# Will this change to a Trainium2 kernel pass its check?

The kernel runs 3 model parts in a row (stable3, qwenmoe, mobilellm) on the 8 cores of one Trainium2 chip. It is written with Tile and Bass and kept as a source tree under src/, which a build step joins into one file. The check builds it, runs it in the instruction-level simulator with the race detector on, and compares the outputs with a reference. The source before the change passes.

## The change

~~~diff
--- a/src/common/consts.py
+++ b/src/common/consts.py
@@ -12,6 +12,7 @@
     Buf("c.dull", (512,), BF, "setup", "end"),
     Buf("c.who", (4,), F32, "setup", "end"),
     Buf("c.eps", (1,), F32, "setup", "end"),
+    Buf("probe", (1,), F32, "setup", "end"),
 ]
 BANKS = [Bank(f"warm{b}", b, (512,)) for b in (1, 5, 7)]
 def who_table():
--- a/src/common/exchange.py
+++ b/src/common/exchange.py
@@ -25,6 +25,15 @@
         self.arrivals[name] = self.handle.wait_inc(sem, n, acquire=[dest[:]], block_collective=route.alone)
         self.cx.stream.advance()
         return dest
+    def probe(self, name):
+        cx, (i, _) = self.cx, self.routes[name]
+        if not hasattr(cx, "probe_sem"):
+            cx.probe_sem = cx.tc.alloc_semaphore("probe")
+            cx.probe_tile = cx.arena.sb("probe")
+        with cx.tc.tile_critical(done={(cx.probe_sem, 1): [cx.probe_tile]}, name=f"probe {name}"):
+            for v in range(2, 17, 2):
+                cx.nc.gpsimd.wait_ge(self.handle.sems[i].sem, v)
+            cx.nc.gpsimd.memset(cx.probe_tile[:], 0.0).then_inc(cx.probe_sem, 1)
 def fold_rows(cx, name, slots, mine, banks, spans, first=True):
     rows = cx.rows_of[banks[0][:].shape[0]]
     groups = [
--- a/src/schedule.py
+++ b/src/schedule.py
@@ -60,15 +60,15 @@
     ("s.gateup", s_gateup.gateup, tables.log_exp),
     ("s.downa", partial(s_output.send, part="a")),
     ("s.downb", partial(s_output.send, part="b")),
-    ("x1a", partial(s_output.share, part="a")),
-    ("x1b", partial(s_output.share, part="b")),
+    ("x1a", lambda cx: cx.exchange.probe("x1a.slots"), partial(s_output.share, part="a")),
+    ("x1b", lambda cx: cx.exchange.probe("x1b.slots"), partial(s_output.share, part="b"), lambda cx: cx.exchange.probe("x1b")),
     ("prepare", q_norm.prepare, m_prepare.gains, m_prepare.angles, m_prepare.rope_matrix, m_prepare.picks, consts.spreads, m_output.pick,
      s_output.pick_spread, s_output.keep_warm),
     ("q.norm", q_norm.norm, q_gateup.first),
     ("q.factors", q_norm.factors, tables.silu),
     ("q.gateup", q_gateup.pipeline, tables.log_exp),
     ("q.downa", q_down.down_a),
-    ("x2", q_output.share),
+    ("x2", q_output.share, lambda cx: cx.exchange.probe("x2")),
     ("m.keys", m_prepare.start_keys, m_prepare.keys),
     ("x2.take", q_output.take),
     ("m.qkv", m_qkv.tokens, m_qkv.project),
@@ -88,7 +88,7 @@
     ("q.downb", q_down.finish_b),
     ("y1", q_output.send_rest),
     ("m.down", m_mlp.down),
-    ("m.out", m_output.share),
+    ("m.out", m_output.share, lambda cx: cx.exchange.probe("y1.slots"), lambda cx: cx.exchange.probe("y2.slots")),
     ("y1.sum", q_output.sum_rest),
     ("x1c", s_output.share_c),
     ("m.sum", m_output.total),
~~~

## Review

The change adds a probe method to src/common/exchange.py that waits on route semaphores at 2, 4, up to 16 from gpsimd. This read asks how the exchange allocates routes, handles and semaphores, and how a wait is placed.

~~~text
$ cat -n src/common/exchange.py | sed -n '1,70p'
1	from src.common.base import BF, GROUPS, P, Buf
2	from src.common.folds import G
3	from src.common.lines import pump
4	WORDS = {
5	    "scatter rows": dict(rearrange="R (S p) f -> S (R p) f"),
6	    "gather rows": dict(repeat="R p f -> S (R p) f"),
7	    "gather spread": dict(repeat="R (g p) f -> S (R p) (g f)", sizes=dict(g=G)),
8	}
9	class Route:
10	    def __init__(self, name, kind, shape, alone=False, parts=P):
11	        self.name, self.kind, self.shape, self.alone, self.parts = name, kind, shape, alone, parts
12	    def buffer(self):
13	        return Buf(self.name, self.shape, BF, "setup", "end", self.parts)
14	class Exchange:
15	    def __init__(self, cx, stack, routes):
16	        self.cx, self.routes = cx, {r.name: (i, r) for i, r in enumerate(routes)}
17	        self.dests, self.arrivals = {r.name: cx.arena.sb(r.name) for r in routes}, {}
18	        self.handle = stack.enter_context(
19	            cx.tc.collective(replica_groups=GROUPS, shared_outs=[d[:] for d in self.dests.values()], sems=len(routes))
20	        )
21	    def send(self, name, source):
22	        i, route = self.routes[name]
23	        dest, sem = self.dests[name], self.handle.sems[i]
24	        n = self.handle.remote_dma_broadcast_einops(dest[:], source, remote_sem=sem, **WORDS[route.kind])
25	        self.arrivals[name] = self.handle.wait_inc(sem, n, acquire=[dest[:]], block_collective=route.alone)
26	        self.cx.stream.advance()
27	        return dest
28	def fold_rows(cx, name, slots, mine, banks, spans, first=True):
29	    rows = cx.rows_of[banks[0][:].shape[0]]
30	    groups = [
31	        ([(bank[:], rows[:], slots[:, span], first, True)], bank, [[(mine, mine[:, span], bank[:])]])
32	        for bank, span in zip(banks, spans)
33	    ]
34	    pump(cx, name, groups, [slots, rows])
~~~

Those lines show one semaphore per route, a broadcast incrementing it, and wait_inc called with that semaphore, n and dest in acquire. Hazards to look at are a cleared or never reached count, a critical block that blocks gpsimd, and the placement of "probe". This search over src asks which routes exist, with which kinds and shapes, which sends use each route, and which of them are blocking.

~~~text
$ grep -rnE 'Route\(|exchange|GROUPS|Exchange\(|tc\.collective|tile_critical|alloc_semaphore|wait_ge' src
src/qwenmoe/output.py:10:    cx.x2_slots = cx.exchange.send("x2", rows[:])
src/qwenmoe/output.py:21:    cx.y1_slots = cx.exchange.send("y1.slots", cx.q_part[:].rearrange("p j t -> p (j t)"))
src/qwenmoe/output.py:26:    cx.y1 = cx.exchange.send("y1", mine[:])[:].rearrange("p (j t) -> p j t", t=T)
src/qwenmoe/plan.py:2:from src.common.exchange import Route
src/qwenmoe/plan.py:25:    Route("x2", "scatter rows", (NEXT,), alone=True, parts=T),
src/qwenmoe/plan.py:26:    Route("y1.slots", "scatter rows", (J * T,)),
src/qwenmoe/plan.py:27:    Route("y1", "gather spread", (J * T,)),
src/stable3/output.py:1:from src.common.exchange import fold_rows
src/stable3/output.py:10:    cx.x1_slots[part] = cx.exchange.send(f"x1{part}.slots", mine[:])
src/stable3/output.py:19:    cx.x1[part] = cx.exchange.send(f"x1{part}", mine[:])
src/stable3/output.py:26:    cx.x1["c"] = cx.exchange.send("x1c", mine[:])
src/stable3/plan.py:2:from src.common.exchange import Route
src/stable3/plan.py:24:    *[Route(f"x1{p}.slots", "scatter rows", (hi - lo,), parts=T) for p, (lo, hi) in PARTS.items()],
src/stable3/plan.py:25:    *[Route(f"x1{p}", "gather rows", (1024,), parts=T) for p in "ab"],
src/stable3/plan.py:26:    Route("x1c", "gather spread", (512,), parts=T),
src/mobilellm/config.py:6:GROUPS, SLOTS = 9, 6
src/mobilellm/output.py:7:    cx.y2_slots = cx.exchange.send("y2.slots", cx.m_part[:])
src/mobilellm/output.py:11:    cx.y2 = cx.exchange.send("y2", mine[:])
src/mobilellm/plan.py:2:from src.common.exchange import Route
src/mobilellm/plan.py:5:from src.mobilellm.config import COUPLES, D, E, GROUPS, HEAD, HID, J, KV, M, OWN, Q, ROWS, S, SLOTS, T
src/mobilellm/plan.py:31:    Buf("m.pT", (SLOTS, GROUPS, 12), BF, "m.weights", "m.values"),
src/mobilellm/plan.py:48:    Route("x3.slots", "gather rows", (D,), parts=96),
src/mobilellm/plan.py:49:    Route("y2.slots", "scatter rows", (D,), parts=T),
src/mobilellm/plan.py:50:    Route("y2", "gather spread", (D,), parts=T),
src/mobilellm/plan.py:90:    yield Load("m.keys", (SLOTS * E,), pieces(128, [0, 4, GROUPS], _cache("k")))
src/mobilellm/plan.py:96:    yield Load("m.vals", (SLOTS * E,), pieces(128, [0, 4, GROUPS], _cache("v")))
src/mobilellm/attend.py:3:from src.mobilellm.config import COUPLES, E, GROUPS, ROWS, S, SLOTS
src/mobilellm/attend.py:35:        for q in range(GROUPS):
src/mobilellm/attend.py:37:            first, last = i == 0 and q == 0, i == SLOTS - 2 and q == GROUPS - 1
src/mobilellm/oproj.py:20:    cx.x3_slots = cx.exchange.send("x3.slots", mine[:])
src/schedule.py:5:from src.common.exchange import Exchange
src/schedule.py:52:def open_exchange(cx):
src/schedule.py:53:    cx.exchange = Exchange(cx, cx.stack, ROUTES)
src/schedule.py:58:    ("setup", tables.log_exp, open_exchange, s_norm.load, consts.setup, start_stream),
src/common/base.py:9:GROUPS = [list(range(CORES))]
src/common/lines.py:9:        engine.wait_ge(self.sem, value)
src/common/lines.py:14:            cx.line_sems = {n: cx.tc.alloc_semaphore(f"line_{n}") for n in ("pe", "act", "dve")}
src/common/lines.py:17:        self.guard = self.cx.tc.tile_critical(done=self.done, name=self.name)
src/common/stream.py:23:        self.sems = [cx.tc.alloc_semaphore(f"stream{i}") for i in range(SEMS)]
src/common/stream.py:31:            if load.hold and load.hold not in self.cx.exchange.arrivals:
(44 lines in all)
~~~

Open hazards are the count reached per route and the order of the probe against the sends on Pool. The search pointed to src/schedule.py lines 52 to 58 for the exchange. This read asks where in the traced order each probe stands against its send and against what follows.

~~~text
$ cat -n src/schedule.py | sed -n '18,97p'
18	from src.qwenmoe import gateup as q_gateup
19	from src.qwenmoe import norm as q_norm
20	from src.qwenmoe import output as q_output
21	from src.qwenmoe import plan as q_plan
22	from src.stable3 import config as s_config
23	from src.stable3 import gateup as s_gateup
24	from src.stable3 import norm as s_norm
25	from src.stable3 import output as s_output
26	from src.stable3 import plan as s_plan
27	class Context:
28	    def __init__(self, tc, ins, outs):
29	        self.tc, self.nc, self.ins, self.outs = tc, tc.nc, ins, outs
30	def loads():
31	    yield from s_plan.gate_up_loads()
32	    yield from s_plan.down_loads("a")
33	    yield from s_plan.down_loads("b")
34	    yield from q_plan.gate_up_loads()
35	    yield from q_plan.down_loads("a", range(4))
36	    yield from m_plan.key_loads()
37	    yield from m_plan.qkv_loads()
38	    yield from q_plan.down_loads("b", [0])
39	    yield from m_plan.value_loads()
40	    yield from m_plan.out_loads()
41	    yield from m_plan.mlp_loads()
42	    yield from s_plan.down_loads("c")
43	    yield from q_plan.down_loads("b", [1, 2, 3])
44	HOLDS = {}
45	assert {s_config.EPS, q_config.EPS, m_config.EPS} == {consts.EPS}
46	def start_stream(cx):
47	    every = list(loads())
48	    for load in every:
49	        load.hold = HOLDS.get(load.name)
50	    cx.x1_slots, cx.x1 = {}, {}
51	    cx.stream = Stream(cx, every, {"s.up0": (s_norm.gb,), "s.up4": (q_norm.load, m_prepare.load)})
52	def open_exchange(cx):
53	    cx.exchange = Exchange(cx, cx.stack, ROUTES)
54	ROUTES = [*s_plan.ROUTES, *q_plan.ROUTES, *m_plan.ROUTES]
55	BUFFERS = [*consts.BUFFERS, *s_plan.BUFFERS, *q_plan.BUFFERS, *m_plan.BUFFERS, *(r.buffer() for r in ROUTES)]
56	BANKS = [*consts.BANKS, *s_plan.BANKS, *q_plan.BANKS, *m_plan.BANKS]
57	SCHEDULE = (
58	    ("setup", tables.log_exp, open_exchange, s_norm.load, consts.setup, start_stream),
59	    ("s.norm", partial(warm, count=80), s_norm.norm, tables.silu, consts.identify, s_norm.pick),
60	    ("s.gateup", s_gateup.gateup, tables.log_exp),
61	    ("s.downa", partial(s_output.send, part="a")),
62	    ("s.downb", partial(s_output.send, part="b")),
63	    ("x1a", partial(s_output.share, part="a")),
64	    ("x1b", partial(s_output.share, part="b")),
65	    ("prepare", q_norm.prepare, m_prepare.gains, m_prepare.angles, m_prepare.rope_matrix, m_prepare.picks, consts.spreads, m_output.pick,
66	     s_output.pick_spread, s_output.keep_warm),
67	    ("q.norm", q_norm.norm, q_gateup.first),
68	    ("q.factors", q_norm.factors, tables.silu),
69	    ("q.gateup", q_gateup.pipeline, tables.log_exp),
70	    ("q.downa", q_down.down_a),
71	    ("x2", q_output.share),
72	    ("m.keys", m_prepare.start_keys, m_prepare.keys),
73	    ("x2.take", q_output.take),
74	    ("m.qkv", m_qkv.tokens, m_qkv.project),
75	    ("m.rotate", m_qkv.rotate),
76	    ("m.newvals", m_qkv.new_values),
77	    ("m.scores", m_attend.scores),
78	    ("m.softmax", m_attend.softmax_rows, partial(q_down.down_b, e=0)),
79	    ("m.weights", m_attend.weights),
80	    ("m.values", m_attend.values),
81	    ("m.oproj", m_oproj.oproj),
82	    ("x3", m_oproj.share),
83	    ("s.downc", partial(s_output.send, part="c")),
84	    ("q.downb1", partial(q_down.down_b, e=1)),
85	    ("x3.take", m_oproj.take),
86	    ("m.mlp", partial(q_down.down_b, e=2), m_mlp.norm, tables.silu),
87	    ("m.gateup", m_mlp.gateup),
88	    ("q.downb", q_down.finish_b),
89	    ("y1", q_output.send_rest),
90	    ("m.down", m_mlp.down),
91	    ("m.out", m_output.share),
92	    ("y1.sum", q_output.sum_rest),
93	    ("x1c", s_output.share_c),
94	    ("m.sum", m_output.total),
95	    ("y1.rows", s_output.store, q_output.rows),
96	    ("m.rows", m_output.store),
97	    ("end",),
~~~

schedule.py showed every step of the order. A further hazard is that waits at 2 to 14 can be met by increments of different peers. This search asks which text in docs describes the race rules for semaphores.

~~~text
$ grep -rnE '[Ss]emaphore race|race detector|ambiguous|different increments|which increment|intermediate (value|count)|partial (count|wait)|tile_critical.*done|done=' docs
(library or docs, not printed)
~~~

The docs search pointed to programming-models/02-tile.md lines 118 to 160 for critical sections with done. This read asks how such a section is ordered, and which values and semaphores it must list.

~~~text
$ cat -n docs/trainium-docs/programming-models/02-tile.md | sed -n '112,178p'
(library or docs, not printed)
~~~

02-tile.md line 177, item 10, warns that with no added dependency or barrier a section with done can run ahead of earlier ordinary code that a wait in its body needs. This read asks whether the step runner bars movement between steps.

~~~text
$ cat -n src/schedule.py | sed -n '94,150p'
94	    ("m.sum", m_output.total),
95	    ("y1.rows", s_output.store, q_output.rows),
96	    ("m.rows", m_output.store),
97	    ("end",),
98	)
99	def run(tc, ins, outs):
100	    cx = Context(tc, ins, outs)
101	    with ExitStack() as cx.stack:
102	        cx.arena = Arena(tc, cx.stack, BUFFERS, BANKS, [stage for stage, *_ in SCHEDULE])
103	        cx.stack.enter_context(tc.manual_schedule())
104	        for _, *parts in SCHEDULE:
105	            for part in parts:
106	                part(cx)
~~~

schedule.py line 103 showed manual_schedule over the whole trace. Whether manual_schedule keeps Pool in trace order is still open. This search asks whether docs tell how the simulator judges a wait that unordered increments from several sources can meet.

~~~text
$ grep -rnE 'race.{0,80}(semaphore|increment)|(semaphore|increment).{0,80}(race detector|reports a race|raises)|unordered (increment|inc)|concurrent inc|different (engines|sources|producers).{0,40}(increment|semaphore)' docs
(library or docs, not printed)
~~~

The search did not state the simulator's judgement. The docs search before it had pointed to engines/05-dma-engines.md line 152, on intermediate values. This read asks what it says follows from such a wait, and whether it names a report.

~~~text
$ cat -n docs/trainium-docs/engines/05-dma-engines.md | sed -n '143,160p'
(library or docs, not printed)
~~~

This read of src/common/base.py, whose line 9 sets GROUPS, asks how Buf and Arena place the new probe tile, and what CORES is.

~~~text
$ cat -n src/common/base.py | sed -n '1,80p'
1	from concourse import mybir
2	BF = mybir.dt.bfloat16
3	F32 = mybir.dt.float32
4	ALU = mybir.AluOpType
5	ACT = mybir.ActivationFunctionType
6	AX = mybir.AxisListType
7	P = 128
8	CORES = 8
9	GROUPS = [list(range(CORES))]
10	SIZE = {BF: 2, F32: 4}
11	class Buf:
12	    def __init__(self, name, shape, dtype, born, dies, parts=P):
13	        self.name, self.shape, self.dtype, self.born, self.dies, self.parts = name, tuple(shape), dtype, born, dies, parts
14	    @property
15	    def bytes(self):
16	        n = SIZE[self.dtype]
17	        for d in self.shape:
18	            n *= d
19	        return -(-n // 32) * 32
20	class Bank:
21	    def __init__(self, name, bank, shape, dtype=F32, parts=P):
22	        self.name, self.bank, self.shape, self.dtype, self.parts = name, bank, tuple(shape), dtype, parts
~~~

This search asks whether docs say manual_schedule keeps trace order on an engine, which decides if a probe can precede its send, and what one broadcast adds.

~~~text
$ grep -rnE 'manual_schedule|remote.{0,60}(16|two|2 per)|broadcast.{0,60}(adds|increments)' docs/trainium-docs/programming-models/02-tile.md
(library or docs, not printed)
~~~

02-tile.md line 184 showed that manual_schedule without engines= keeps the issue order of every engine as written; 05-dma line 152 named no report; base.py set CORES to 8 and rounds probe to 32 bytes, but holds no Arena. This search asks for the Arena's limits and which functions hold the sends.

~~~text
$ grep -rnE 'class Arena|def (sb|ps|place|fits|send|share|share_c|total|send_rest)\b|SBUF|LIMIT|[Ll]imit|alloc_sbuf|capacity|192|196608|212|sb_bytes|highest|\.born|\.dies' src
src/qwenmoe/output.py:6:def share(cx):
src/qwenmoe/output.py:20:def send_rest(cx):
src/qwenmoe/output.py:29:    def place(i, n, bank):
src/stable3/output.py:8:def send(cx, part):
src/stable3/output.py:11:def share(cx, part):
src/stable3/output.py:22:def share_c(cx):
src/mobilellm/config.py:4:B, KV, G, E, S = 12, 3, 3, 64, 192
src/mobilellm/output.py:6:def share(cx):
src/mobilellm/output.py:8:def total(cx):
src/mobilellm/qkv.py:13:    name, lo, hi = [*[("q", 128 * i, 128 * i + 128) for i in range(4)], ("k", 0, 128), ("v", 0, 128), ("q", 512, 576), ("k", 128, 192), ("v", 128, 192)][m]
src/mobilellm/qkv.py:49:    nc.tensor.transpose(vbank[:, 128:192], cx.m_qkv[:64, 8], cx.eye[:64, :64])
src/mobilellm/oproj.py:16:def share(cx):
src/common/base.py:13:        self.name, self.shape, self.dtype, self.born, self.dies, self.parts = name, tuple(shape), dtype, born, dies, parts
src/common/arena.py:16:    for b in sorted(buffers, key=lambda b: (b.dies != stages[-1], at[b.born], -b.bytes, b.name)):
src/common/arena.py:17:        lo, hi = at[b.born], at[b.dies]
src/common/arena.py:21:        assert options, f"SBUF plan: no room for {b.name}"
src/common/arena.py:25:class Arena:
src/common/arena.py:37:    def sb(self, name):
src/common/arena.py:42:    def ps(self, name):
src/common/stream.py:26:    def fits(self, start, size):
src/common/exchange.py:21:    def send(self, name, source):
src/build.py:181:    def place(name):
~~~

The search listed s_output, q_output and m_output functions that hold the sends, and src/common/arena.py line 21 with its assertion, but not the space left, the per-peer count or the detector's rule. These stay open. Open question for the check: does the detector reject a wait at 2 that any of the unordered peers' increments can meet?

## Verdict

1. The change adds Pool waits at 2, 4, up to 16 on six route semaphores, a memset, and a buffer of 32 bytes on each of 128 partitions (base.py lines 7, 12 and 15 to 19).
2. Before, send took its count n from the broadcast and passed it to wait_inc (exchange.py lines 24 and 25).
3. Order: 02-tile.md line 177 warns that with no added dependency or barrier a section with done can run ahead of earlier ordinary code that a wait in its body needs. schedule.py line 103 opens manual_schedule without engines=, and by 02-tile.md line 184 each engine then issues in written order inside that region. Each probe follows its send in SCHEDULE, so no cycle shows in those lines.
4. Total: the per-peer count was not printed. Base.py sets eight cores, so 16 is likely two per core; a smaller total would hang. Open, small weight.
5. Memory: arena.py line 21 asserts room. The room left was not read. Open, small weight.
6. The done count uses probe_sem, listed with the tile; 02-tile.md line 157 counts it across sections. The route semaphores are not listed; the broadcast on exchange.py line 24 takes them as remote_sem.
7. Main risk: on one route, the eight cores' increments have no order among themselves. A wait at 2 to 14 can be met by any of them, and later increments are not ordered with that wait. 05-dma line 152 says, of the 16 engine increments of one DMA, that a count short of 16 leaves open which data is there. The detector's rule was not found, so this is open, and likely reported as a semaphore race.

Forecast: semaphore race.

## The check

~~~text
tile_stack_stable3_qwenmoe_mobilellm.py: 39 modules, 1361 lines
E   concourse.bass_interp.WorkerRaceCondition: Worker process crashed during simulation: 3 (exit code 1), 5 (exit code 1)
E   Worker 3 raised bass_rust.SemaphoreRace: core 4 (I-940) increments semaphore 101:collective_0_88 from 2 to 4 and is ordered neither after Pool (I-1022)'s wait for it >= 2 nor after core 2 (I-940) (incremented it to 2), which that wait counted: on hardware it may land first and be what that wait saw instead.
E   (The other workers' errors are in this exception's `raised`, and on stderr.)
1 failed
~~~

## Finding the cause

The check answered the question: Worker 3 raised SemaphoreRace, since core 4's I-940 raises semaphore 101 and is ordered neither after Pool I-1022's wait for 2 nor after core 2's I-940, which that wait counted. This search of check.log asks whether other workers name other semaphores, counts or totals, such as a step to 16.

~~~text
$ grep -rnE 'SemaphoreRace|increments semaphore|collective_0|to 16|>= 1[46]|total' check.log
29:bass_rust.SemaphoreRace: Pool (I-1022) waits for semaphore $101 collective_0_88 >= 2, which can be met by core 2 (I-940) (incremented it to 2) and also by core 4 (I-940) (incremented it to 4): on hardware the wait may pass after either.
45:bass_rust.SemaphoreRace: core 4 (I-940) increments semaphore 101:collective_0_88 from 2 to 4 and is ordered neither after Pool (I-1022)'s wait for it >= 2 nor after core 2 (I-940) (incremented it to 2), which that wait counted: on hardware it may land first and be what that wait saw instead.
60:E   Worker 3 raised bass_rust.SemaphoreRace: core 4 (I-940) increments semaphore 101:collective_0_88 from 2 to 4 and is ordered neither after Pool (I-1022)'s wait for it >= 2 nor after core 2 (I-940) (incremented it to 2), which that wait counted: on hardware it may land first and be what that wait saw instead.
~~~

This search asks where src uses the value n that send gets from the broadcast, since a full-count wait in the probe needs that number at its call.

~~~text
$ grep -rnE 'arrivals|\.probe|handle\.|range\(2, 17' src
src/schedule.py:63:    ("x1a", lambda cx: cx.exchange.probe("x1a.slots"), partial(s_output.share, part="a")),
src/schedule.py:64:    ("x1b", lambda cx: cx.exchange.probe("x1b.slots"), partial(s_output.share, part="b"), lambda cx: cx.exchange.probe("x1b")),
src/schedule.py:71:    ("x2", q_output.share, lambda cx: cx.exchange.probe("x2")),
src/schedule.py:91:    ("m.out", m_output.share, lambda cx: cx.exchange.probe("y1.slots"), lambda cx: cx.exchange.probe("y2.slots")),
src/common/stream.py:31:            if load.hold and load.hold not in self.cx.exchange.arrivals:
src/common/stream.py:53:            after(cx, section, cx.exchange.arrivals[load.hold], "the exchange has the DMA engines to itself")
src/common/exchange.py:17:        self.dests, self.arrivals = {r.name: cx.arena.sb(r.name) for r in routes}, {}
src/common/exchange.py:23:        dest, sem = self.dests[name], self.handle.sems[i]
src/common/exchange.py:24:        n = self.handle.remote_dma_broadcast_einops(dest[:], source, remote_sem=sem, **WORDS[route.kind])
src/common/exchange.py:25:        self.arrivals[name] = self.handle.wait_inc(sem, n, acquire=[dest[:]], block_collective=route.alone)
src/common/exchange.py:31:            cx.probe_sem = cx.tc.alloc_semaphore("probe")
src/common/exchange.py:32:            cx.probe_tile = cx.arena.sb("probe")
src/common/exchange.py:33:        with cx.tc.tile_critical(done={(cx.probe_sem, 1): [cx.probe_tile]}, name=f"probe {name}"):
src/common/exchange.py:34:            for v in range(2, 17, 2):
src/common/exchange.py:35:                cx.nc.gpsimd.wait_ge(self.handle.sems[i].sem, v)
src/common/exchange.py:36:            cx.nc.gpsimd.memset(cx.probe_tile[:], 0.0).then_inc(cx.probe_sem, 1)
~~~

check.log lines 29 and 45 name semaphore 101 with two unordered increments of 2, and no total; the src search showed exchange.py lines 34 and 35 as the probe's waits and line 24 as the source of n. Does the check pass when each probe waits once for the n of its own route?

The message names Pool I-1022's wait for collective_0_88 >= 2. check.log line 29 says core 2 can meet it, raising the count to 2, and so can core 4, raising it to 4. Both increments come from I-940 on different cores, and line 45 says that core 4's is ordered neither after core 2's nor after the wait. exchange.py lines 34 and 35 of the change make that wait: the loop starts at 2, one core's increment, and goes on in twos, so its other waits below the full count can likely be met by different cores too. Before the change, wait_inc on lines 24 and 25 announced the whole n of the send. A wait for n needs every increment that the send announced, so no other choice of increments can meet it. The patch keeps n for each route and lets the probe wait for it once.

~~~diff
--- a/src/common/exchange.py
+++ b/src/common/exchange.py
@@ -14,7 +14,7 @@
 class Exchange:
     def __init__(self, cx, stack, routes):
         self.cx, self.routes = cx, {r.name: (i, r) for i, r in enumerate(routes)}
-        self.dests, self.arrivals = {r.name: cx.arena.sb(r.name) for r in routes}, {}
+        self.dests, self.arrivals, self.counts = {r.name: cx.arena.sb(r.name) for r in routes}, {}, {}
         self.handle = stack.enter_context(
             cx.tc.collective(replica_groups=GROUPS, shared_outs=[d[:] for d in self.dests.values()], sems=len(routes))
         )
@@ -23,6 +23,7 @@
         dest, sem = self.dests[name], self.handle.sems[i]
         n = self.handle.remote_dma_broadcast_einops(dest[:], source, remote_sem=sem, **WORDS[route.kind])
         self.arrivals[name] = self.handle.wait_inc(sem, n, acquire=[dest[:]], block_collective=route.alone)
+        self.counts[name] = n
         self.cx.stream.advance()
         return dest
     def probe(self, name):
@@ -31,8 +32,7 @@
             cx.probe_sem = cx.tc.alloc_semaphore("probe")
             cx.probe_tile = cx.arena.sb("probe")
         with cx.tc.tile_critical(done={(cx.probe_sem, 1): [cx.probe_tile]}, name=f"probe {name}"):
-            for v in range(2, 17, 2):
-                cx.nc.gpsimd.wait_ge(self.handle.sems[i].sem, v)
+            cx.nc.gpsimd.wait_ge(self.handle.sems[i].sem, self.counts[name])
             cx.nc.gpsimd.memset(cx.probe_tile[:], 0.0).then_inc(cx.probe_sem, 1)
 def fold_rows(cx, name, slots, mine, banks, spans, first=True):
     rows = cx.rows_of[banks[0][:].shape[0]]
~~~

The check likely passes: each probe stands after its send in the written order, and its wait for n needs every announced increment. What could still fail is a race on another route or a Pool order that blocks a peer, neither of which has shown in the output.

~~~text
tile_stack_stable3_qwenmoe_mobilellm.py: 39 modules, 1361 lines
Relative error of output 0 in the simulator: 3.004e-03
Relative error of output 1 in the simulator: 4.562e-03
Relative error of output 2 in the simulator: 5.947e-03
1 passed
~~~

The fix was run again with one part left out at a time (lines of the changed kernel):
- src/common/exchange.py:17: needed; without it: E   AttributeError: 'common_exchange__Exchange' object has no attribute 'counts'
- src/common/exchange.py:26: needed; without it: E   KeyError: 'x1a.slots'
- src/common/exchange.py:34: needed; without it: E   concourse.bass_interp.WorkerRaceCondition: Worker process crashed during simulation: 2 (exit code 1), 4 (exit code 1), 5 (exit code 1)

## Why

The change's probe in src/common/exchange.py makes Pool wait on a route's semaphore at 2, 4 and so on up to 16. The check raised SemaphoreRace on semaphore 101, collective_0_88: Pool I-1022's wait for 2 counted core 2's I-940, and core 4's I-940 was ordered neither after that increment nor after the wait. The messages do not name the route. With one wait per probe for n, the count that the broadcast call inside send returns, the check passed; leaving out that part of the fix brought a WorkerRaceCondition back. The runs did not isolate the waits at 4 to 14.

In these runs a wait at 2, which either of two unordered increments could meet, failed, while the whole n held, as passed to wait_inc before the change and as waited for in the version that passed.

Read before the verdict: src/common/exchange.py:1-70, src/schedule.py:18-97, docs/trainium-docs/programming-models/02-tile.md:112-178, src/schedule.py:94-150, docs/trainium-docs/engines/05-dma-engines.md:143-160, src/common/base.py:1-80.
